# Will this change to a Trainium2 kernel pass its check?

The kernel runs 3 model parts in a row (loftr, citri, dsdec) on the 8 cores of one Trainium2 chip. It is written with Tile and Bass and kept as a source tree under src/, which a build step joins into one file. The check builds it, runs it in the instruction-level simulator with the race detector on, and compares the outputs with a reference. The source before the change passes.

## The change

~~~diff
--- a/src/citri/down.py
+++ b/src/citri/down.py
@@ -49,21 +49,22 @@
             nc.vector.tensor_scalar(a.psend[:, o, :], out, bias, None, OP.add).then_inc(k.dve, 1)
     late = sum(o >= 5 for o in blocks)
     return n._replace(pe=n.pe + len(blocks), act=n.act + len(blocks) - late, dve=n.dve + late)
+OWN = (6, 5)
 def own(k, n, blocks):
     for o in blocks:
-        out = k.a.f32(6 + o // 4)[:, o % 4 * 128:o % 4 * 128 + 128]
+        out = k.a.f32(OWN[o // 4])[:, o % 4 * 128:o % 4 * 128 + 128]
         product(k, out, ((block(k.a.wdown, i, o), k.a.hid2[:, i, 0, 0:128]) for i in range(8)), start=o % 4 == 0, stop=False, shared=True)
     return n
-def parts(k, n):
+def parts(k, n, h):
+    a = k.a
     k.nc.tensor.wait_ge(k.pair.parts, HALF)
-    for h in range(2):
-        k.nc.tensor.matmul(k.a.f32(6 + h), k.a.ident[:], k.a.precv[:, 4 * h:4 * h + 4, :], start=False, stop=True, skip_group_check=True).then_inc(k.pe, 1)
-    return n._replace(pe=n.pe + 2)
-def gated(k, n, h, pe):
+    k.nc.tensor.matmul(a.f32(OWN[h]), a.ident[:], a.precv[:, 4 * h:4 * h + 4, :], start=False, stop=True, skip_group_check=True).then_inc(k.pe, 1)
+    return n._replace(pe=n.pe + 1)
+def gated(k, n, blocks, pe):
     a = k.a
     k.nc.vector.wait_ge(k.pe, pe)
-    for o in range(4 * h, 4 * h + 4):
-        src = a.f32(6 + h)[:, o % 4 * 128:o % 4 * 128 + 128]
+    for o in blocks:
+        src = a.f32(OWN[o // 4])[:, o % 4 * 128:o % 4 * 128 + 128]
         k.nc.vector.scalar_tensor_tensor(a.y1T[:, o, :], src, a.gl[:, 2, o:o + 1], a.y0o[:, o % 4, :], OP.mult, OP.add).then_inc(k.dve, 1)
-    return n._replace(dve=n.dve + 4)
+    return n._replace(dve=n.dve + len(blocks))
 
--- a/src/citri/out.py
+++ b/src/citri/out.py
@@ -1,7 +1,7 @@
 def turn(k, n, dve, mark):
     nc, a = k.nc, k.a
+    nc.tensor.wait_ge(k.dve, dve)
     for b in range(8):
-        nc.tensor.wait_ge(k.dve, dve - 7 + max(b, 4))
         ins = nc.tensor.transpose(a.bf(6)[:, b * 128:b * 128 + 128], a.y1T[:, b, :], a.ident[:])
     ins.then_inc(k.pe, 1)
     nc.scalar.wait_ge(k.pe, n.pe + 1)
--- a/src/citri/plan.py
+++ b/src/citri/plan.py
@@ -3,6 +3,6 @@
     "ones10 vc2 diag wdown vr3 vc3 csb cs turn ub mu2 c2 c2q rs3 pat qs qpad whose "
 )
 PAIR = (
-    "brow pat y0o gb2 h3 h3p hid2 vc2 wup wdown wsq wuk ysb lat4 lat5 rot latT3 vc3 wq3 wkv wex "
+    "brow pat y0o gb2 h3 h3p hid2 vc2 wup wdown wsq wuk ysb latT3 vc3 wq3 wkv wex "
 )
 
--- a/src/common/kernel.py
+++ b/src/common/kernel.py
@@ -7,7 +7,7 @@
 RING = 8
 SMALL = "gains taps citri dsdec edge x0 x1 loftr keys values latent bdown"
 SECTIONS = "state dense pair gate attend project mlp final"
-MARKS = "taps begun norm3 state gate kvs qs mixs os hid3 pair y0 y0r y1r h3 parts rows1 y1 out0 out1 out2 out3"
+MARKS = "taps begun begun1 norm3 state gate kvs qs mixs os hid3 pair y0 y0r y1r h3 parts rows1 y1 out0 out1 out2 out3"
 ROWS = "y0 y1 fs"
 class Kernel:
     def __init__(self, tc, ins, outs):
--- a/src/dsdec/cache.py
+++ b/src/dsdec/cache.py
@@ -28,17 +28,16 @@
             copy(k.a.latT[first + i][:, 2 * h:2 * h + 2, :].rearrange("p c s -> p (c s)"), k.a.bf(pair[h])).then_inc(sem, 1)
     m = len(banks)
     return n._replace(act=n.act + (0 if alone else m), dve=n.dve + (len(halves) * m if alone else m))
-def latents(k, n, first, banks):
-    banks = [(x, y, (k.act, n.act + left), (k.dve, n.dve + left)) for x, y, left in banks]
+def latents(k, n, first, *banks):
     return copied(k, turned(k, n, first, banks), first, banks, n.pe)
-def rotary(k, n, banks):
+def rotary(k, n, i, bank, *free):
     nc, a = k.nc, k.a
     stream.wait(nc.tensor, k, ROT)
-    for i in range(3):
-        bank = a.bf(banks[i])
-        transposes.turn(k, banks[i], ((a.rot[:, 2 * i + b, j, :], b * 512 + j * 128) for b in range(2) for j in range(4))).then_inc(k.pe, 1)
-        engine, copy, sem = ((nc.scalar, nc.scalar.copy, k.act) if i == 1 else (nc.vector, nc.vector.tensor_copy, k.dve))
-        engine.wait_ge(k.pe, n.pe + i + 1)
-        copy(a.rotT[:, 2 * i:2 * i + 2, :].rearrange("p b s -> p (b s)"), bank[0:64, :]).then_inc(sem, 1)
-    return n._replace(pe=n.pe + 3, act=n.act + 1, dve=n.dve + 2)
+    for sem, value in free:
+        nc.tensor.wait_ge(sem, value)
+    transposes.turn(k, bank, ((a.rot[:, 2 * i + b, j, :], b * 512 + j * 128) for b in range(2) for j in range(4))).then_inc(k.pe, 1)
+    engine, copy, sem = ((nc.scalar, nc.scalar.copy, k.act) if i == 1 else (nc.vector, nc.vector.tensor_copy, k.dve))
+    engine.wait_ge(k.pe, n.pe + 1)
+    copy(a.rotT[:, 2 * i:2 * i + 2, :].rearrange("p b s -> p (b s)"), a.bf(bank)[0:64, :]).then_inc(sem, 1)
+    return n._replace(pe=n.pe + 1, act=n.act + (i == 1), dve=n.dve + (i != 1))
 
--- a/src/dsdec/latent.py
+++ b/src/dsdec/latent.py
@@ -15,11 +15,11 @@
     nc.vector.tensor_tensor(a.newg[:], lat, spread(a.vc3[:, VEC["g_c"]:VEC["g_c"] + 4], 2, 6), OP.mult).then_inc(k.dve, 1)
     nc.vector.tensor_copy(a.krt[:], a.bf(0)[0:64, 24:30]).then_inc(k.dve, 1)
     return n._replace(act=n.act + 1, dve=n.dve + 2)
-def sums(k, n):
+def sums(k, n, g):
     nc, a = k.nc, k.a
-    nc.tensor.wait_ge(k.act, n.act)
+    nc.tensor.wait_ge(k.act, g.act)
     product(k, a.f32(1)[:, 0:6], ((a.ones5[:], a.lsq[:, c * 6:c * 6 + 6]) for c in range(4))).then_inc(k.pe, 1)
-    nc.tensor.wait_ge(k.dve, n.dve)
+    nc.tensor.wait_ge(k.dve, g.dve)
     nc.tensor.matmul(a.f32(2)[0:64, 0:6], a.turn[:], a.krt[:], start=True, stop=True).then_inc(k.pe, 1)
     nc.scalar.wait_ge(k.pe, n.pe + 1)
     nc.scalar.activation(out=a.lrs[:], in_=a.f32(1)[:, 0:6], func=AF.Ln, bias=a.eps[:, 1:2]).then_inc(k.act, 1)
--- a/src/dsdec/load.py
+++ b/src/dsdec/load.py
@@ -1,8 +1,8 @@
 from src.common import stream
 def cache(k, b):
     return k.a.lat[b][:], k.ins["dsdec_lat_past"][b].rearrange("(p j) c -> p j c", p=128), ()
-def columns_of(k, tile, name):
-    return tile[:, :, 0:352], k.ins["dsdec_w_" + name].rearrange("(b p) c -> p b c", p=128), ()
+def columns_of(k, tile, name, *credits):
+    return stream.pieces((tile[:, :, 0:352], k.ins["dsdec_w_" + name].rearrange("(b p) c -> p b c", p=128), credits))
 def values(k, b):
     return k.a.wuv[b][:], k.ins["dsdec_w_uv"].rearrange("(b p) h e -> p b (h e)", p=128)[:, b], ()
 def keys(k):
@@ -13,12 +13,13 @@
     return stream.pieces((k.a.wq3[:], k.ins["dsdec_w_q"].rearrange("(b p) c -> p b c", p=128), ()))
 def latent(k):
     k.nc.sync.dma_start(out=k.a.wkv[:], in_=k.ins["dsdec_w_kv"].rearrange("(b p) c -> p b c", p=128)).then_inc(k.small.latent, 16)
-def second(k):
-    return [*(cache(k, b) for b in range(4, 6)), rotary(k)]
 def third(k):
-    return [*(values(k, b) for b in range(4)), (k.a.wo3[:], k.ins["dsdec_w_o"].rearrange("(b p) c -> p b c", p=128), ())]
+    return [*(cache(k, b) for b in range(4, 6)), rotary(k), *(values(k, b) for b in range(4))]
 def fourth(k):
-    return [*stream.pieces(columns_of(k, k.a.wgate, "gate")), *stream.pieces(columns_of(k, k.a.wupg, "up")), *down(k)]
+    o = k.a.wo3[:], k.ins["dsdec_w_o"].rearrange("(b p) c -> p b c", p=128), ()
+    return [o, *columns_of(k, k.a.wgate, "gate"), *down(k)]
+def up(k, pe):
+    return columns_of(k, k.a.wupg, "up", (k.pe, pe))
 def down(k):
     w = k.ins["dsdec_w_down"].rearrange("(r i) c -> i r c", r=8)
     t = k.a.wdown3[:].rearrange("p (r o) c -> p r o c", o=3)
--- a/src/dsdec/plan.py
+++ b/src/dsdec/plan.py
@@ -1,10 +1,10 @@
-LAT, WUK, WQ, ROT, WUV, WO, WGATE, WUP, WDOWN = (2, 7, 14, 15, 24, 25), 22, 17, 26, 27, 31, 32, 36, 40
+LAT, WUK, WQ, ROT, WUV, WO, WGATE, WUP, WDOWN = (2, 7, 14, 15, 24, 25), 22, 17, 26, 27, 31, 32, 39, 36
 GATE = (
-    "ident eps e2r sq sqb vc2 gl wex wuk x3f x3 x3q r3 r3c ones10 wq3 wkv qn qr turn wukT rot rotT lat4 lat5 latT4 latT5 wuv0 wuv1 wuv2 wuv3 wo3 wdown hid2 precv y0o y1T "
+    "ident eps e2r sq sqb vc2 gl wex wuk x3f x3 x3q r3 r3c ones10 wq3 wkv qn qr turn wukT rot rotT lat4 lat5 latT4 latT5 wuv0 wuv1 wuv2 wuv3 wdown hid2 "
 )
 ATTEND = (
-    "ones5 ident eps qall qpad kvall latn lsq newg lrs vc3 krt turn latT0 latT1 latT2 latT3 latT4 latT5 rotT newT P smx sown snew dg PT whose pn PTn lat0 lat1 lat2 lat3 lat4 lat5 ctxT wuv0 wuv1 wuv2 "
-    "wuv3 wgate wupg wdown3 fall "
+    "wdown hid2 precv gl y0o y1T ones5 ident eps qall qpad kvall latn lsq newg lrs vc3 krt turn latT0 latT1 latT2 latT3 latT4 latT5 rotT newT P smx sown snew dg PT whose pn PTn lat0 lat1 lat2 lat3 lat4 lat5 ctxT wuv0 wuv1 wuv2 "
+    "wuv3 wo3 wgate wupg wdown3 fall "
 )
 PROJECT = (
     "ones5 wo3 mixall "
--- a/src/dsdec/scores.py
+++ b/src/dsdec/scores.py
@@ -1,6 +1,6 @@
 from src.common.gemm import product
 from src.common.ops import AX, OP
-BANKS, NEW = (4, 6), 5
+BANKS, NEW = (4, 7), 3
 def pack(k, n):
     for h, (copy, sem) in enumerate(((k.nc.vector.tensor_copy, k.dve), (k.nc.scalar.copy, k.act))):
         src = k.a.qall[:].rearrange("p r (c h) b -> p h c b r", h=2)[:, h]
--- a/src/dsdec/vectors.py
+++ b/src/dsdec/vectors.py
@@ -34,7 +34,8 @@
         for i in range(3):
             k.nc.vector.memset(a.whose[32 * i:32 * i + 32, t, 3 * t + i:3 * t + i + 1], 1.0).then_inc(k.dve, 1)
     return n._replace(dve=n.dve + 7, pool=n.pool + 2)
-def pad(k, n, w):
+def pad(k, n, w, pe=0):
+    k.nc.gpsimd.wait_ge(k.pe, pe)
     k.nc.gpsimd.memset(w[:, :, 352:384], 0.0).then_inc(k.pool, 1)
     return n._replace(pool=n.pool + 1)
 def gains(k, n, w, first, width, *ready):
--- a/src/schedule.py
+++ b/src/schedule.py
@@ -126,7 +126,6 @@
         stream.behind(k, 1)
         stream.run(k, plan2.WSQ, [load2.squeeze(k), load3.keys(k), load2.excite(k)])
         load3.latent(k)
-        stream.run(k, plan3.LAT[4], load3.second(k))
         n = up.run(k, n, False, free=[before - 3 + b for b in range(4)], between=down.rows(k, n, before))
         n = cache.copied(k, n._replace(pe=n.pe + 1), 3, two, pe)
         n = gate.sums(k, n, k.mark.gate)
@@ -139,57 +138,62 @@
     return n
 def third(k, n):
     a = k.a
-    with section(k, "gate", "01234567", plan3.GATE, ("kvs", 1, "kvs"), ("qs", 2, "qs y1r")):
+    with section(k, "gate", "0123456", plan3.GATE, ("kvs", 1, "kvs"), ("qs", 2, "qs")):
         stream.behind(k, 2)
-        stream.run(k, plan3.WUV, load3.third(k))
+        stream.run(k, plan3.LAT[4], load3.third(k))
         t = cache.turn_keys(k, n, 5)
         n = gate.excite(k, t, lambda n: cache.copy_keys(k, n, 5, t.pe))
         n = down.own(k, n, range(4))
         n = gate.forward(k, n)
         n = q = query3.project(k, n)
         n = query3.absorb(k, n, q, k.mark.qs, k.mark.kvs)
-        n = w = down.parts(k, down.own(k, n, range(4, 8)))
-        n = down.gated(k, n, 0, w.pe - 1)
-        k.nc.tensor.wait_ge(k.mark.qs, 2)
-        k.nc.tensor.wait_ge(k.mark.kvs, 1)
-        n = cache.rotary(k, n, (1, 2, 3))
-        n = g = down.gated(k, n, 1, w.pe)
-        n = cache.latents(k, n, 4, ((4, 0, 0), (5, 1, 0)))
-        n = out2.turn(k, n, g.dve, k.mark.y1r)
+        n = r = cache.rotary(k, n, 0, 2)
+        n = cache.rotary(k, n, 1, 0, (k.act, q.act))
+        n = cache.latents(k, n, 4, (5, 1, (k.mark.qs, 2), (k.mark.qs, 2)))
+        n = cache.latents(k, n, 5, (3, 2, (k.mark.kvs, 1), (k.dve, r.dve)))
+        n = cache.rotary(k, n, 2, 4)
         close(k, n, "gate")
     return n
 def fourth(k, n):
-    with section(k, "attend", "01234567", plan3.ATTEND, ("mixs", 1, "mixs")):
+    with section(k, "attend", "01234567", plan3.ATTEND, ("mixs", 1, "mixs"), ("begun1", 1, "y1r")):
+        k.nc.gpsimd.nop().then_inc(k.mark.begun1, 1)
         stream.behind(k, 3)
-        stream.run(k, plan3.WGATE, load3.fourth(k))
+        stream.run(k, plan3.WO, load3.fourth(k))
         t = latent.turn(k, n)
         n = p = scores.pack(k, t)
         n = final.blank(k, n)
-        n = vectors.pad(k, vectors.pad(k, n, k.a.wgate), k.a.wupg)
+        n = vectors.pad(k, n, k.a.wgate)
+        n = y = down.parts(k, down.own(k, n, range(4, 6)), 0)
+        n = down.gated(k, n, range(2), y.pe)
         n = g = latent.gains(k, n, t.pe)
+        n = down.gated(k, n, range(2, 4), y.pe)
         k.nc.tensor.wait_ge(k.act, p.act)
         k.nc.tensor.wait_ge(k.dve, p.dve)
         n = scores.past(k, n, 0, range(2))
-        n = key = latent.sums(k, n)
+        n = key = latent.sums(k, n, g)
         n = u = scores.past(k, n, 0, range(2, 5))
         n = weights.maximum(k, n, 0, u.pe)
         n = scores.new(k, n, key.dve)
         n = b = weights.bias(k, n, 0)
         n = e = weights.powers(k, n, 0, b.dve)
         n = v = scores.past(k, n, 1, range(5))
+        n = down.own(k, n, range(6, 8))
+        n = y = down.parts(k, n, 1)
+        stream.run(k, plan3.WUP, load3.up(k, y.pe))
+        n = vectors.pad(k, n, k.a.wupg, y.pe)
         n = f = weights.factors(k, n, 0, e.act)
         n = c = weights.turn(k, n, 0, f.dve)
         n = weights.maximum(k, n, 1, v.pe)
         n = b = weights.bias(k, n, 1)
         n = x = latent.back(k, n, key.dve)
-        consts.warm(k, 7, 8)
+        n = y = down.gated(k, n, range(4, 8), y.pe)
         n = e = weights.powers(k, n, 1, b.dve)
+        n = out2.turn(k, n, y.dve, k.mark.y1r)
         n = context.context(k, n, 0, (0, 1), ((k.act, c.act), (k.dve, x.dve)))
         n = f = weights.factors(k, n, 1, e.act)
         n = c = weights.turn(k, n, 1, f.dve)
         n = context.context(k, n, 0, (2, 3), ())
         n = context.context(k, n, 1, range(4), ((k.dve, c.dve),))
-        consts.warm(k, 7, 4)
         n = context.copies(k, n, n.pe)
         n = context.mix(k, n, k.mark.mixs)
         consts.warm(k, 3, 24)
@@ -210,20 +214,20 @@
     n = third(k, n)
     query3.scatter(k)
     stream.release(k)
+    n = fourth(k, n)
     with solo(k, "rows1", k.y1[:, :], a.y1r[:]):
         rows.send(k, (out2.places(k, k.y1), k.far.y1, k.sent.y1, ((k.mark.y1r, 1),)))
         k.nc.gpsimd.nop().then_inc(k.mark.rows1, 1)
     k.tc.no_sync_barrier()
-    n = fourth(k, n)
-    with solo(k, "y0", k.y0[:, :], a.y0r[:]):
-        rows.landed(k, k.y0, k.far.y0, pieces[0], out.places(k, k.y0), k.own.y0, (k.mark.y0r, 1), k.mark.y0)
-    rows.store(k, k.y0[:, :], k.outs[0][:, :])
     oproj3.gather_mix(k)
     with section(k, "project", "34", plan3.PROJECT, ("os", 1, "os")):
         n = oproj3.oproj(k, n, k.mark.os)
         consts.warm(k, 3, 32)
         close(k, n, "project")
-    oproj3.gather_o(k)
+    with solo(k, "y0", k.y0[:, :], a.y0r[:]):
+        rows.landed(k, k.y0, k.far.y0, pieces[0], out.places(k, k.y0), k.own.y0, (k.mark.y0r, 1), k.mark.y0)
+    sent = oproj3.gather_o(k)
+    rows.store(k, k.y0[:, :], k.outs[0][:, :], sent)
     with section(k, "mlp", "2356", plan3.MLP, ("hid3", 1, "hid3")):
         consts.warm(k, 6, 16)
         n = mlp3.norm(k, n)
~~~

## Review

The change moves the lat4, lat5 and rot loads, the second half of the down projection and the y1 turn between sections. What do the lines of src/schedule.py from 80 on, beginning before the pair section, show of the calls in the pair and gate sections?

~~~text
$ cat -n src/schedule.py | sed -n '80,158p'
80	            return cache.turned(k, n, 1, late[1])
81	        n = mlp.norm(k, n, *between(k, 0, (3, 4, (k.act, 0), (k.act, 0))), more)
82	        n = mlp.up(k, n)
83	        n = cache.copied(k, n, 1, late[1], late[0], alone=True)
84	        vectors.vectors(k)
85	        n = vectors.turn(k, n)
86	        n = mlp.down(k, n)
87	        stream.run(k, plan2.WUP, [*load2.up(k), *(load3.cache(k, b) for b in range(2, 4))])
88	        stream.run(k, plan2.WDOWN, [load2.down(k, o.pe), *load3.queries(k)])
89	        down.bias(k)
90	        n, ready = conv.edges(k, n)
91	        n = load2.columns(k, vectors.columns(k, n, 2), 3)
92	        n = conv.run(k, n, ready)
93	        c = n.pe
94	        n = norm2.bias(k, vectors.blank(k, n))
95	        k.nc.gpsimd.nop().then_inc(k.mark.begun, 1)
96	        pe, one, two = [], ((6, 4, (k.act, 0), (k.act, n.act + 6)),), []
97	        def fill(i, n):
98	            pe.append(n.pe)
99	            if i == 0:
100	                return out.copy(k, out.turn(k, n), n.pe + 2, (0,))
101	            if i == 1:
102	                return cache.turned(k, n, 2, one)
103	            if i == 2:
104	                n = cache.copied(k, n, 2, one, pe[1], alone=True, halves=(0,))
105	                two.append((7, 6, (k.act, 0), (k.dve, n.dve)))
106	                return n
107	            k.nc.scalar.wait_ge(k.act, n.act)
108	            k.nc.scalar.nop().then_inc(k.mark.norm3, 1)
109	            k.nc.scalar.preload_act_table_set("gelu_apprx_tanh_and_others")
110	            return out.copy(k, cache.turned(k, n, 3, two), pe[0] + 2, (1, 2))
111	        n = norm2.run(k, n, c, fill)
112	        k.nc.vector.wait_ge(k.dve, n.dve)
113	        k.nc.vector.nop().then_inc(k.mark.h3, 1)
114	        h3 = n.dve
115	        n = cache.copied(k, n, 2, one, pe[1], alone=True, halves=(1,))
116	        k.nc.scalar.wait_ge(k.act, n.act)
117	        k.nc.scalar.nop().then_inc(k.mark.y0r, 1)
118	        close(k, n, "dense")
119	    k.tc.no_sync_barrier()
120	    return n, h3, pe[3], two
121	def half(k, n, dve, pe, two):
122	    with section(k, "pair", "012367", plan2.PAIR, ("gate", 3, "e2s psend", "45")):
123	        n = up.run(k, n, True, dve)
124	        n = vectors.gains(k, n, k.a.wq3, 0, 384, *(stream.landed(k, plan3.WQ + i) for i in range(stream.PIECES)))
125	        before = n.act
126	        stream.behind(k, 1)
127	        stream.run(k, plan2.WSQ, [load2.squeeze(k), load3.keys(k), load2.excite(k)])
128	        load3.latent(k)
129	        stream.run(k, plan3.LAT[4], load3.second(k))
130	        n = up.run(k, n, False, free=[before - 3 + b for b in range(4)], between=down.rows(k, n, before))
131	        n = cache.copied(k, n._replace(pe=n.pe + 1), 3, two, pe)
132	        n = gate.sums(k, n, k.mark.gate)
133	        m, act = n, n.act
134	        n = down.partial(k, n, range(1), act)
135	        n = gate.squeeze(k, n, k.mark.gate)
136	        n = vectors.gains(k, n, k.a.wkv, 0, 72, (k.small.latent, 16))
137	        n = down.partial(k, n, range(1, 8), act)
138	        close(k, n, "pair")
139	    return n
140	def third(k, n):
141	    a = k.a
142	    with section(k, "gate", "01234567", plan3.GATE, ("kvs", 1, "kvs"), ("qs", 2, "qs y1r")):
143	        stream.behind(k, 2)
144	        stream.run(k, plan3.WUV, load3.third(k))
145	        t = cache.turn_keys(k, n, 5)
146	        n = gate.excite(k, t, lambda n: cache.copy_keys(k, n, 5, t.pe))
147	        n = down.own(k, n, range(4))
148	        n = gate.forward(k, n)
149	        n = q = query3.project(k, n)
150	        n = query3.absorb(k, n, q, k.mark.qs, k.mark.kvs)
151	        n = w = down.parts(k, down.own(k, n, range(4, 8)))
152	        n = down.gated(k, n, 0, w.pe - 1)
153	        k.nc.tensor.wait_ge(k.mark.qs, 2)
154	        k.nc.tensor.wait_ge(k.mark.kvs, 1)
155	        n = cache.rotary(k, n, (1, 2, 3))
156	        n = g = down.gated(k, n, 1, w.pe)
157	        n = cache.latents(k, n, 4, ((4, 0, 0), (5, 1, 0)))
158	        n = out2.turn(k, n, g.dve, k.mark.y1r)
~~~

What do lines 158 to 235 of src/schedule.py show of the present attend section and of the rows, stores and gathers that follow it?

~~~text
$ cat -n src/schedule.py | sed -n '158,235p'
158	        n = out2.turn(k, n, g.dve, k.mark.y1r)
159	        close(k, n, "gate")
160	    return n
161	def fourth(k, n):
162	    with section(k, "attend", "01234567", plan3.ATTEND, ("mixs", 1, "mixs")):
163	        stream.behind(k, 3)
164	        stream.run(k, plan3.WGATE, load3.fourth(k))
165	        t = latent.turn(k, n)
166	        n = p = scores.pack(k, t)
167	        n = final.blank(k, n)
168	        n = vectors.pad(k, vectors.pad(k, n, k.a.wgate), k.a.wupg)
169	        n = g = latent.gains(k, n, t.pe)
170	        k.nc.tensor.wait_ge(k.act, p.act)
171	        k.nc.tensor.wait_ge(k.dve, p.dve)
172	        n = scores.past(k, n, 0, range(2))
173	        n = key = latent.sums(k, n)
174	        n = u = scores.past(k, n, 0, range(2, 5))
175	        n = weights.maximum(k, n, 0, u.pe)
176	        n = scores.new(k, n, key.dve)
177	        n = b = weights.bias(k, n, 0)
178	        n = e = weights.powers(k, n, 0, b.dve)
179	        n = v = scores.past(k, n, 1, range(5))
180	        n = f = weights.factors(k, n, 0, e.act)
181	        n = c = weights.turn(k, n, 0, f.dve)
182	        n = weights.maximum(k, n, 1, v.pe)
183	        n = b = weights.bias(k, n, 1)
184	        n = x = latent.back(k, n, key.dve)
185	        consts.warm(k, 7, 8)
186	        n = e = weights.powers(k, n, 1, b.dve)
187	        n = context.context(k, n, 0, (0, 1), ((k.act, c.act), (k.dve, x.dve)))
188	        n = f = weights.factors(k, n, 1, e.act)
189	        n = c = weights.turn(k, n, 1, f.dve)
190	        n = context.context(k, n, 0, (2, 3), ())
191	        n = context.context(k, n, 1, range(4), ((k.dve, c.dve),))
192	        consts.warm(k, 7, 4)
193	        n = context.copies(k, n, n.pe)
194	        n = context.mix(k, n, k.mark.mixs)
195	        consts.warm(k, 3, 24)
196	        close(k, n, "attend")
197	    return n
198	def run(k):
199	    a = k.a
200	    pieces = [len(rows.sends(places[0])) for places in (out.places(k, k.y0), out2.places(k, k.y1))]
201	    n = first(k)
202	    state.gather(k)
203	    n, *two = second(k, n)
204	    pair.norm(k, lambda arm: rows.arm_sends(k, arm, out.places(k, k.y0), k.far.y0, k.sent.y0, ((k.mark.y0r, 1),)), k.y0[:, :], a.y0r[:])
205	    stream.release(k)
206	    n = half(k, n, *two)
207	    gate.gather(k)
208	    stream.release(k)
209	    pair.parts(k, n)
210	    n = third(k, n)
211	    query3.scatter(k)
212	    stream.release(k)
213	    with solo(k, "rows1", k.y1[:, :], a.y1r[:]):
214	        rows.send(k, (out2.places(k, k.y1), k.far.y1, k.sent.y1, ((k.mark.y1r, 1),)))
215	        k.nc.gpsimd.nop().then_inc(k.mark.rows1, 1)
216	    k.tc.no_sync_barrier()
217	    n = fourth(k, n)
218	    with solo(k, "y0", k.y0[:, :], a.y0r[:]):
219	        rows.landed(k, k.y0, k.far.y0, pieces[0], out.places(k, k.y0), k.own.y0, (k.mark.y0r, 1), k.mark.y0)
220	    rows.store(k, k.y0[:, :], k.outs[0][:, :])
221	    oproj3.gather_mix(k)
222	    with section(k, "project", "34", plan3.PROJECT, ("os", 1, "os")):
223	        n = oproj3.oproj(k, n, k.mark.os)
224	        consts.warm(k, 3, 32)
225	        close(k, n, "project")
226	    oproj3.gather_o(k)
227	    with section(k, "mlp", "2356", plan3.MLP, ("hid3", 1, "hid3")):
228	        consts.warm(k, 6, 16)
229	        n = mlp3.norm(k, n)
230	        n = mlp3.gate(k, n, k.mark.hid3)
231	        consts.warm(k, 6, 24)
232	        close(k, n, "mlp")
233	    with solo(k, "y1", k.y1[:, :], a.y1r[:]):
234	        rows.landed(k, k.y1, k.far.y1, pieces[1], out2.places(k, k.y1), k.own.y1, (k.mark.y1r, 1), k.mark.y1)
235	    sent = mlp3.gather_hidden(k)
~~~

Lines 80 to 235 of src/schedule.py show stream.run with a start index and a list of loads. How does src/common/stream.py number the loads and wait for them, and what does behind do?

~~~text
$ cat -n src/common/stream.py | sed -n '1,80p'
1	from src.common.kernel import RING
2	def run(k, first, loads):
3	    sp = k.nc.sync
4	    for i, (out, src, credits) in enumerate(loads, first):
5	        if i >= RING:
6	            sp.wait_ge(k.ring[i % RING], 16 * (i // RING))
7	        for sem, value in credits:
8	            sp.wait_ge(sem, value)
9	        sp.dma_start(out=out, in_=src).then_inc(k.ring[i % RING], 16)
10	PIECES = 4
11	def pieces(load):
12	    out, src, credits = load
13	    m = out.shape[1] // PIECES
14	    return [(out[:, i * m:i * m + m], src[:, i * m:i * m + m], () if i else credits) for i in range(PIECES)]
15	def landed(k, i):
16	    return k.ring[i % RING], 16 * (i // RING + 1)
17	def wait(engine, k, i, count=1):
18	    for j in range(count):
19	        engine.wait_ge(*landed(k, i + j))
20	def release(k):
21	    k.tc.no_sync_barrier()
22	    k.nc.gpsimd.nop().then_inc(k.go, 1)
23	    k.tc.no_sync_barrier()
24	def behind(k, i):
25	    k.nc.sync.wait_ge(k.go, i)
~~~

Which files of src/ hold the tiles that the change touches, so that the placement and the reader files can be opened?

~~~text
$ grep -rnE 'lat4|lat5|wgate|wupg|precv|y0o|y1T|\bgl\b|wo3|y1r|rotT|\bident\b' src
src/citri/down.py:60:        k.nc.tensor.matmul(k.a.f32(6 + h), k.a.ident[:], k.a.precv[:, 4 * h:4 * h + 4, :], start=False, stop=True, skip_group_check=True).then_inc(k.pe, 1)
src/citri/down.py:67:        k.nc.vector.scalar_tensor_tensor(a.y1T[:, o, :], src, a.gl[:, 2, o:o + 1], a.y0o[:, o % 4, :], OP.mult, OP.add).then_inc(k.dve, 1)
src/citri/gate.py:12:    nc.gpsimd.tensor_copy(a.e2s[:, X].rearrange("p (b c) -> p b c", b=4), a.y0o[:, :, NEXT]).then_inc(mark, 1)
src/citri/gate.py:45:    nc.vector.tensor_tensor(a.gl[:, 1, :], a.f32(4)[:, 0:8], a.vc2[:, VEC["b_ex"]:VEC["b_ex"] + 8], OP.add).then_inc(k.dve, 1)
src/citri/gate.py:47:    nc.scalar.activation(out=a.gl[:, 1, :], in_=a.gl[:, 1, :], func=AF.Tanh, scale=0.5).then_inc(k.act, 1)
src/citri/gate.py:50:    nc.vector.scalar_tensor_tensor(a.gl[:, 2, :], a.gl[:, 1, :], 1.0, a.gl[:, 0, :], OP.add, OP.mult).then_inc(k.dve, 1)
src/citri/gate.py:58:    nc.vector.tensor_tensor(a.x3f[:], a.x3f[:], spread(a.gl[:, 2, :], 2, 48), OP.mult).then_inc(k.dve, 1)
src/citri/plan.py:6:    "brow pat y0o gb2 h3 h3p hid2 vc2 wup wdown wsq wuk ysb lat4 lat5 rot latT3 vc3 wq3 wkv wex "
src/citri/conv.py:20:        nc.gpsimd.tensor_copy(a.y0o[:, :, at:at + m], a.y0c[:, :, first:first + m]).then_inc(k.pool, 1)
src/citri/load.py:23:    k.nc.scalar.mul(k.a.gl[:, 0, :], k.a.vc2[:, 129:137], 0.5).then_inc(k.act, 1)
src/citri/out.py:5:        ins = nc.tensor.transpose(a.bf(6)[:, b * 128:b * 128 + 128], a.y1T[:, b, :], a.ident[:])
src/citri/out.py:8:    nc.scalar.copy(a.y1r[:], a.bf(6)).then_inc(mark, 1)
src/citri/out.py:11:    return [[(every[96 + 116 * r:212 + 116 * r, :], k.a.y1r[0:116, :]), (every[12 * r:12 * r + 12, :], k.a.y1r[116:128, :])] for r in range(8)]
src/citri/pair.py:10:    with solo(k, "parts", k.a.psend[:], k.a.precv[:]):
src/citri/pair.py:11:        exchange.to_partner(k, ((k.pair.credit, HALF), (k.act, n.act), (k.dve, n.dve)), k.a.precv[:], k.a.psend[:], k.pair.parts)
src/schedule.py:142:    with section(k, "gate", "01234567", plan3.GATE, ("kvs", 1, "kvs"), ("qs", 2, "qs y1r")):
src/schedule.py:158:        n = out2.turn(k, n, g.dve, k.mark.y1r)
src/schedule.py:168:        n = vectors.pad(k, vectors.pad(k, n, k.a.wgate), k.a.wupg)
src/schedule.py:213:    with solo(k, "rows1", k.y1[:, :], a.y1r[:]):
src/schedule.py:214:        rows.send(k, (out2.places(k, k.y1), k.far.y1, k.sent.y1, ((k.mark.y1r, 1),)))
src/schedule.py:233:    with solo(k, "y1", k.y1[:, :], a.y1r[:]):
src/schedule.py:234:        rows.landed(k, k.y1, k.far.y1, pieces[1], out2.places(k, k.y1), k.own.y1, (k.mark.y1r, 1), k.mark.y1)
src/common/arena.py:14:    ("ident", [128, 128], BF), ("ones5", [128, 128], BF), ("ones10", [128, 128], BF), ("ones11", [128, 128], BF),
src/common/arena.py:27:KEEP = [("y0c", [128, 4, 184], BF), ("y0o", [128, 4, 128], BF), ("y0r", [128, 2, 512], BF)]
src/common/arena.py:31:    ("hid2", [128, 8, 2, 132], BF), ("pat", [128, 14], BF), ("precv", [128, 8, 128], BF), ("ysb", [128, 8], BF),
src/common/arena.py:32:    ("e2s", [128, 121], BF), ("e2r", [128, 8, 121], BF), ("sq", [128, 4], F32), ("sqb", [128, 1], BF), ("gl", [128, 3, 8], F32),
src/common/arena.py:33:    ("y1T", [128, 8, 128], BF), ("y1r", [128, 1024], BF),
src/common/arena.py:40:    ("y2T", [128, 16, 48], BF), *((f"y2r{q}", [48, 512], BF) for q in range(4)), ("rotT", [64, 6, 512], BF),
src/common/arena.py:50:W1C = [("wupg", [128, 16, 384], BF)]
src/common/arena.py:54:W3B = [("wgate", [128, 16, 384], BF), ("hidall", [128, 8, 144], BF), ("fall", [128, 8, 96], BF)]
src/common/arena.py:57:DIAGB = [*((f"latT{b}", [128, 4, 512], BF) for b in range(3, 6)), ("wo3", [128, 16, 256], BF)]
src/common/consts.py:14:    nc.gpsimd.memset(a.ident[:], 0.0).then_inc(k.pool, 1)
src/common/consts.py:16:    nc.gpsimd.affine_select(out=a.ident[:], in_=a.ident[:], compare_op=OP.not_equal, fill=1.0, base=0, pattern=[[-1, 128]], channel_multiplier=1).then_inc(k.pool, 1)
src/common/transposes.py:4:        ins = k.nc.tensor.transpose(k.a.bf(bank)[0:m, at:at + n], src, k.a.ident[0:n, 0:n])
src/common/kernel.py:10:MARKS = "taps begun norm3 state gate kvs qs mixs os hid3 pair y0 y0r y1r h3 parts rows1 y1 out0 out1 out2 out3"
src/loftr/state.py:13:    product(k, out, ((a.ident[:], a.sall[:, r, :]) for r in range(8))).then_inc(k.pe, 1)
src/loftr/plan.py:3:    "ident ones5 ones10 ones11 e0 eps edge x vr1 brow vc1 xh st1 mv1 rs1 hT neg ek kk vv qT sn sd wk wv wq vr2 vr2b vr1b "
src/loftr/plan.py:6:    "ident eps e0 x edge vr1b vr2b gl lat0 lat1 lat2 lat3 latT0 latT1 latT2 wq3 sall sn sd qT neg mixT brow wo x1b ones5 mu1 c1 c1q rs2 h2 gb1 vc1 wmup hid1 wmdown y0c y0o "
src/loftr/oproj.py:12:            add(k, b, a.x[:m, t, c], a.ident[:m, :m], start=b % 2 == 0 and t == 0, cols=slice(first, first + m))
src/dsdec/mlp.py:27:    for w, load, bank in ((a.wgate, WGATE, 2), (a.wupg, WUP, 3)):
(54 lines in all)
~~~

The schedule shows cache.turn_keys, cache.rotary and cache.latents in the gate section. Which engines, waits and banks does src/dsdec/cache.py use for them?

~~~text
$ cat -n src/dsdec/cache.py | sed -n '1,50p'
1	from src.common import stream
2	from src.dsdec.plan import LAT, ROT, WUK
3	from src.common import transposes
4	def turn_keys(k, n, bank):
5	    stream.wait(k.nc.tensor, k, WUK)
6	    transposes.turn(k, bank, ((k.a.wuk[:, c, h, :], h * 512 + c * 128) for h in range(2) for c in range(4))).then_inc(k.pe, 1)
7	    return n._replace(pe=n.pe + 1)
8	def copy_keys(k, n, bank, pe):
9	    k.nc.vector.wait_ge(k.pe, pe)
10	    k.nc.vector.tensor_copy(k.a.wukT[:].rearrange("p h c -> p (h c)"), k.a.bf(bank)).then_inc(k.dve, 1)
11	    return n._replace(dve=n.dve + 1)
12	def turned(k, n, first, banks):
13	    for i, (*pair, one, two) in enumerate(banks):
14	        for h in range(2):
15	            k.nc.tensor.wait_ge(*(one, two)[h])
16	            if h == 0:
17	                stream.wait(k.nc.tensor, k, LAT[first + i])
18	            cols = [slice(128 * (2 * h + c), 128 * (2 * h + c) + 128) for c in range(2)]
19	            transposes.turn(k, pair[h], ((k.a.lat[first + i][:, j, cols[c]], c * 512 + j * 128) for c in range(2) for j in range(4))).then_inc(k.pe, 1)
20	    return n._replace(pe=n.pe + 2 * len(banks))
21	def copied(k, n, first, banks, pe, alone=False, halves=(0, 1)):
22	    nc = k.nc
23	    act, dve = (nc.scalar, nc.scalar.copy, k.act), (nc.vector, nc.vector.tensor_copy, k.dve)
24	    for i, (*pair, _, _) in enumerate(banks):
25	        for h in halves:
26	            engine, copy, sem = (dve if alone else act, dve)[h]
27	            engine.wait_ge(k.pe, pe + 2 * i + h + 1)
28	            copy(k.a.latT[first + i][:, 2 * h:2 * h + 2, :].rearrange("p c s -> p (c s)"), k.a.bf(pair[h])).then_inc(sem, 1)
29	    m = len(banks)
30	    return n._replace(act=n.act + (0 if alone else m), dve=n.dve + (len(halves) * m if alone else m))
31	def latents(k, n, first, banks):
32	    banks = [(x, y, (k.act, n.act + left), (k.dve, n.dve + left)) for x, y, left in banks]
33	    return copied(k, turned(k, n, first, banks), first, banks, n.pe)
34	def rotary(k, n, banks):
35	    nc, a = k.nc, k.a
36	    stream.wait(nc.tensor, k, ROT)
37	    for i in range(3):
38	        bank = a.bf(banks[i])
39	        transposes.turn(k, banks[i], ((a.rot[:, 2 * i + b, j, :], b * 512 + j * 128) for b in range(2) for j in range(4))).then_inc(k.pe, 1)
40	        engine, copy, sem = ((nc.scalar, nc.scalar.copy, k.act) if i == 1 else (nc.vector, nc.vector.tensor_copy, k.dve))
41	        engine.wait_ge(k.pe, n.pe + i + 1)
42	        copy(a.rotT[:, 2 * i:2 * i + 2, :].rearrange("p b s -> p (b s)"), bank[0:64, :]).then_inc(sem, 1)
43	    return n._replace(pe=n.pe + 3, act=n.act + 1, dve=n.dve + 2)
~~~

The grep in src/ pointed to src/common/arena.py for the tiles. Its lines from 41 on hold the wider tiles and the placement. At which bases do lat4, lat5, rot, wo3, wgate, wupg and wdown lie?

~~~text
$ cat -n src/common/arena.py | sed -n '41,104p'
41	]
42	PSEND = [("psend", [128, 8, 128], BF)]
43	ACT3B = [
44	    ("mixs", [128, 16, 6], BF), ("mixall", [128, 8, 96], BF), ("os", [128, 2, 48], BF), ("oall", [128, 8, 96], BF),
45	    ("xn", [128, 16, 48], F32), ("xnq", [128, 16, 48], BF), ("xg2", [128, 16, 48], BF), ("r4", [128, 48], F32),
46	    ("gt", [128, 3, 48], F32), ("tt", [128, 3, 48], F32), ("ut", [128, 3, 48], F32), ("hid3", [128, 3, 48], BF), ("fs", [128, 96], BF),
47	]
48	W1 = [("wk", [128, 4, 512], BF), ("wv", [128, 4, 512], BF), ("wq", [128, 4, 512], BF), ("wo", [128, 4, 512], BF)]
49	W1B = [("wdown", [128, 8, 1024], BF)]
50	W1C = [("wupg", [128, 16, 384], BF)]
51	W2 = [("wmup", [128, 4, 1024], BF), ("wmdown", [128, 8, 512], BF)]
52	W2B = [(f"wuv{b}", [128, 2048], BF) for b in range(4)]
53	W3 = [("wup", [128, 8, 1024], BF)]
54	W3B = [("wgate", [128, 16, 384], BF), ("hidall", [128, 8, 144], BF), ("fall", [128, 8, 96], BF)]
55	W4 = [(f"latT{b}", [128, 4, 512], BF) for b in range(3)]
56	DIAG = [("diag", [128, 8, 11, 128], BF)]
57	DIAGB = [*((f"latT{b}", [128, 4, 512], BF) for b in range(3, 6)), ("wo3", [128, 16, 256], BF)]
58	LATE = [("wdown3", [128, 24, 256], BF)]
59	OWN = [("wq3", [128, 16, 384], BF), ("wsq", [128, 8, 128], BF), ("wex", [128, 1024], BF), *((f"lat{b}", [128, 4, 512], BF) for b in range(6)),
60	       ("rot", [128, 6, 4, 64], BF),
61	       ("wkv", [128, 16, 72], BF), ("wuk", [128, 4, 2, 128], BF), ("wukT", [128, 2, 512], BF)]
62	def plan():
63	    spots, marks = {}, {}
64	    def put(mark, base, items, room=None):
65	        got, end = lay(base, *items)
66	        assert room is None or end <= base + room, (mark, end - base, room)
67	        spots.update(got)
68	        marks[mark] = end
69	        return end
70	    a = put("const", BASE, CONST)
71	    b = max(put("act1", a, ACT1), put("act3", a, ACT3))
72	    c = put("keep", b, KEEP)
73	    d = put("act2", c, ACT2)
74	    put("psend", spots["c2"][0], PSEND, 2048)
75	    put("act3b", c, ACT3B, 12832)
76	    e = put("w1", d, W1)
77	    put("w1b", d, W1B, e - d)
78	    put("w1c", d, W1C, e - d)
79	    f = put("w2", e, W2)
80	    put("w2b", e, W2B, f - e)
81	    h = put("w3", f, W3)
82	    put("w3b", f, W3B, h - f)
83	    f = put("w4", h, W4)
84	    g = put("diag", f, DIAG)
85	    put("diagb", f, DIAGB, g - f)
86	    put("own", g, OWN)
87	    put("late", g, LATE, 12288)
88	    return spots, marks
89	class Arena:
90	    def __init__(self, nc):
91	        spots, marks = plan()
92	        0 and print({k: v - BASE for k, v in marks.items()}, "room", END - BASE)
93	        self.slab = nc.alloc_sbuf_tensor("slab", [128, (END - BASE) // 2 - 64], BF)
94	        for name, (offset, shape, dtype) in spots.items():
95	            setattr(self, name, nc.alloc_sbuf_tensor_at(name, shape, dtype, offset=offset))
96	        self.lat, self.latT, self.wuv = ([getattr(self, f"{name}{b}") for b in range(count)] for name, count in (("lat", 6), ("latT", 6), ("wuv", 4)))
97	        self.y2r = [getattr(self, f"y2r{q}") for q in range(4)]
98	        self.bank = [nc.alloc_psum_tensor(f"bank{i}", [128, 512], F32) for i in range(BANKS)]
99	    def pick(self, names, banks=""):
100	        return [getattr(self, n)[:] for n in names.split()] + [self.bank[int(b)][:] for b in banks]
101	    def f32(self, i):
102	        return self.bank[i][:]
103	    def bf(self, i):
104	        return self.bank[i][:].bitcast(BF)
~~~

wupg shares the w1 base with wdown in src/common/arena.py lines 76 to 78. The grep in src/ pointed to src/citri/down.py lines 60 and 67 for precv, gl, y1T and y0o. What do the whole of own, parts, gated and partial in src/citri/down.py wait for, and where do their matmuls start a bank?

~~~text
$ cat -n src/citri/down.py | sed -n '1,70p'
1	from src.citri.config import NEXT, SUM, VEC
2	from src.citri.pair import HALF
3	from src.citri.plan import WDOWN
4	from src.common import stream
5	from src.common.gemm import block, product
6	from src.common.ops import AF, OP
7	W, BANK = 14, 5
8	def begin(k, n):
9	    a = k.a
10	    k.nc.gpsimd.memset(a.pat[:, 0:6], 1.0).then_inc(k.pool, 1)
11	    k.nc.gpsimd.memset(a.pat[:, 6:7], 128.0).then_inc(k.pool, 1)
12	    k.nc.gpsimd.memset(a.pat[:, 7:14], 0.0).then_inc(k.pool, 1)
13	    return n._replace(pool=n.pool + 3)
14	def bias(k):
15	    k.nc.sync.dma_start(out=k.a.brow[0:1, 0:2, :].rearrange("o i c -> o (i c)"), in_=k.ins["citri_b_down0"].rearrange("(o c) -> o c", o=1)).then_inc(k.small.bdown, 16)
16	def rows(k, n, act):
17	    nc, a = k.nc, k.a
18	    out = [a.f32(BANK)[:, o * W:o * W + W] for o in range(8)]
19	    def piece(i):
20	        nc.tensor.wait_ge(k.act, act + i + 1)
21	        for o in range(8):
22	            ins = nc.tensor.matmul(out[o], block(a.wdown, i, o), a.hid2[:, i, :, NEXT.start:SUM + 1:2], start=False, stop=i == 7, skip_group_check=True)
23	        return ins
24	    def between(o):
25	        if o == 0:
26	            stream.wait(nc.tensor, k, WDOWN)
27	            nc.tensor.wait_ge(k.small.bdown, 16)
28	            for i in range(8):
29	                nc.tensor.matmul(out[i], a.brow[:, i // 4, i % 4 * 128:i % 4 * 128 + 128], a.pat[:], start=i == 0, stop=False, skip_group_check=True)
30	        elif o > 1:
31	            piece(o - 2)
32	        if o == 7:
33	            piece(6)
34	            piece(7).then_inc(k.pe, 1)
35	    return between
36	def partial(k, n, blocks, act):
37	    nc, a = k.nc, k.a
38	    for i, o in enumerate(blocks):
39	        out = a.f32(o % 4)[:, 0:128]
40	        if o >= 4:
41	            nc.tensor.wait_ge(k.act, act + o - 3)
42	        product(k, out, ((block(a.wdown, i, o), a.hid2[:, i, 1, 0:128]) for i in range(8))).then_inc(k.pe, 1)
43	        at = VEC["b_down"] + o
44	        bias = a.vc2[:, at:at + 1]
45	        (nc.scalar if o < 5 else nc.vector).wait_ge(k.pe, n.pe + i + 1)
46	        if o < 5:
47	            nc.scalar.activation(out=a.psend[:, o, :], in_=out, func=AF.Identity, bias=bias).then_inc(k.act, 1)
48	        else:
49	            nc.vector.tensor_scalar(a.psend[:, o, :], out, bias, None, OP.add).then_inc(k.dve, 1)
50	    late = sum(o >= 5 for o in blocks)
51	    return n._replace(pe=n.pe + len(blocks), act=n.act + len(blocks) - late, dve=n.dve + late)
52	def own(k, n, blocks):
53	    for o in blocks:
54	        out = k.a.f32(6 + o // 4)[:, o % 4 * 128:o % 4 * 128 + 128]
55	        product(k, out, ((block(k.a.wdown, i, o), k.a.hid2[:, i, 0, 0:128]) for i in range(8)), start=o % 4 == 0, stop=False, shared=True)
56	    return n
57	def parts(k, n):
58	    k.nc.tensor.wait_ge(k.pair.parts, HALF)
59	    for h in range(2):
60	        k.nc.tensor.matmul(k.a.f32(6 + h), k.a.ident[:], k.a.precv[:, 4 * h:4 * h + 4, :], start=False, stop=True, skip_group_check=True).then_inc(k.pe, 1)
61	    return n._replace(pe=n.pe + 2)
62	def gated(k, n, h, pe):
63	    a = k.a
64	    k.nc.vector.wait_ge(k.pe, pe)
65	    for o in range(4 * h, 4 * h + 4):
66	        src = a.f32(6 + h)[:, o % 4 * 128:o % 4 * 128 + 128]
67	        k.nc.vector.scalar_tensor_tensor(a.y1T[:, o, :], src, a.gl[:, 2, o:o + 1], a.y0o[:, o % 4, :], OP.mult, OP.add).then_inc(k.dve, 1)
68	    return n._replace(dve=n.dve + 4)
~~~

The schedule calls query3.project and query3.absorb before the changed rotary and latents calls. Which banks, waits and marks do these functions in src/dsdec/query.py use?

~~~text
$ cat -n src/dsdec/query.py | sed -n '1,75p'
1	from src.common import exchange, stream
2	from src.common.ops import AF, OP, spread
3	from src.dsdec.plan import WQ
4	from src.common.gemm import product
5	def project(k, n):
6	    nc, a = k.nc, k.a
7	    q, r = a.f32(1)[:, 0:96], a.f32(2)[0:64, 0:96]
8	    for h in range(2):
9	        nc.scalar.wait_ge(k.dve, n.dve - 1 + h)
10	        nc.scalar.activation(out=a.x3q[:, 4 * h:4 * h + 4], in_=a.x3[:, 4 * h:4 * h + 4], func=AF.Square).then_inc(k.act, 1)
11	    stream.wait(nc.tensor, k, WQ, stream.PIECES)
12	    def heads(out, at, m):
13	        for h in range(2):
14	            c = slice(h * 192 + at, h * 192 + at + m)
15	            ready = [[(k.dve, n.dve - 1 + i // 4)] if i in (0, 4) else [] for i in range(8)]
16	            ins = product(k, out[:, h * 48:h * 48 + 48], ((a.wq3[:, i, c], a.x3[:, i, :], *ready[i]) for i in range(8)))
17	        ins.then_inc(k.pe, 1)
18	    heads(q, 0, 128)
19	    nc.tensor.wait_ge(k.act, n.act + 2)
20	    product(k, a.f32(4)[:, 0:48], ((a.ones10[:], a.x3q[:, b, :]) for b in range(8))).then_inc(k.pe, 1)
21	    product(k, a.f32(0)[0:48, 0:1], ((a.x3q[:, b, :], a.ones10[:, 0:1]) for b in range(8))).then_inc(k.pe, 1)
22	    heads(r, 128, 64)
23	    for i, (out, src, m) in enumerate(((a.r3[:], a.f32(4)[:, 0:48], 128), (a.r3c[:], a.f32(0)[0:48, 0:1], 48))):
24	        nc.scalar.wait_ge(k.pe, n.pe + i + 2)
25	        nc.scalar.activation(out=out, in_=src, func=AF.Ln, bias=a.eps[:m, 1:2]).then_inc(k.act, 1)
26	        nc.scalar.wait_ge(k.act, n.act + 2 * i + 3)
27	        nc.scalar.activation(out=out, in_=out, func=AF.Exp, scale=-0.5).then_inc(k.act, 1)
28	    for pe, (out, src) in ((1, (a.qn, q)), (4, (a.qr, r))):
29	        nc.vector.wait_ge(k.pe, n.pe + pe)
30	        nc.vector.tensor_copy(out[:].rearrange("p h t -> p (h t)"), src).then_inc(k.dve, 1)
31	    return n._replace(pe=n.pe + 4, act=n.act + 6, dve=n.dve + 2)
32	def absorb(k, n, q, mark, kvs):
33	    nc, a = k.nc, k.a
34	    nc.tensor.wait_ge(k.dve, q.dve - 1)
35	    for c in range(4):
36	        for h in range(2):
37	            at = (2 * c + h) * 48
38	            ins = nc.tensor.matmul(a.f32(5)[:, at:at + 48], a.wukT[:, h, c * 128:c * 128 + 128], a.qn[:, h, :], start=True, stop=True)
39	    ins.then_inc(k.pe, 1)
40	    nc.tensor.wait_ge(k.dve, q.dve)
41	    nc.tensor.matmul(a.f32(1)[0:64, 0:96], a.turn[:], a.qr[:].rearrange("p h t -> p (h t)"), start=True, stop=True).then_inc(k.pe, 1)
42	    nc.tensor.wait_ge(k.small.latent, 16)
43	    kv = a.f32(3)[0:48, 0:72]
44	    product(k, kv, ((a.x3[:, i, :], a.wkv[:, i, :]) for i in range(8))).then_inc(k.pe, 1)
45	    qs = a.qs[:].rearrange("p s i b -> p i s b")
46	    nc.vector.wait_ge(k.act, q.act - 2)
47	    for i, (m, first, count, bank) in enumerate(((128, 0, 8, 5), (64, 8, 2, 1))):
48	        nc.vector.wait_ge(k.pe, n.pe + i + 1)
49	        src = a.f32(bank)[0:m, 0:48 * count].rearrange("p (i s b) -> p i s b", i=count, s=8)
50	        nc.vector.tensor_tensor(qs[0:m, first:first + count], src, spread(a.r3[0:m, :].rearrange("p (s b) -> p s b", s=8), 1, count), OP.mult).then_inc(mark, 1)
51	    nc.scalar.wait_ge(k.act, q.act)
52	    nc.scalar.wait_ge(k.pe, n.pe + 3)
53	    nc.scalar.activation(out=a.kvs[:], in_=kv, func=AF.Copy, scale=a.r3c[:, 0:1]).then_inc(kvs, 1)
54	    return n._replace(pe=n.pe + 3)
55	def scatter(k):
56	    exchange.broadcast(k.tc, (k.a.kvall[:], k.a.kvs[:], dict(rearrange="R (S b) c -> S b R c")),
57	                       (k.a.qall[:].rearrange("p r i b -> p r (i b)"), k.a.qs[:].rearrange("p s i b -> p (s i b)"), dict(rearrange="R p (S f) -> S p R f")))
~~~

The schedule calls scores.pack, past and new in the attend section, and the change moves the second entry of BANKS and NEW. Which banks do lines of src/dsdec/scores.py write, and what do they wait for?

~~~text
$ cat -n src/dsdec/scores.py | sed -n '1,50p'
1	from src.common.gemm import product
2	from src.common.ops import AX, OP
3	BANKS, NEW = (4, 6), 5
4	def pack(k, n):
5	    for h, (copy, sem) in enumerate(((k.nc.vector.tensor_copy, k.dve), (k.nc.scalar.copy, k.act))):
6	        src = k.a.qall[:].rearrange("p r (c h) b -> p h c b r", h=2)[:, h]
7	        copy(k.a.qpad[:].rearrange("p c b (r h) -> p h c b r", h=2)[:, h, :, :, 0:8], src).then_inc(sem, 1)
8	    return n._replace(act=n.act + 1, dve=n.dve + 1)
9	def span(k, t):
10	    return k.a.f32(BANKS[t])[0:96, :]
11	def new_span(k, t):
12	    return k.a.snew[:, t:t + 1]
13	def past(k, n, t, parts):
14	    nc, a = k.nc, k.a
15	    for c in parts:
16	        for i in range(3):
17	            b, p = 3 * t + i, 128 if c < 4 else 64
18	            keys = a.latT[b][:, c, :] if c < 4 else a.rotT[:, b, :]
19	            ins = nc.tensor.matmul(span(k, t)[32 * i:32 * i + 32], a.qpad[0:p, c, b, :], keys, start=c == 0, stop=c == 4)
20	    if parts[-1] == 4:
21	        ins.then_inc(k.pe, 1)
22	        n = n._replace(pe=n.pe + 1)
23	    return n
24	def new(k, n, keys):
25	    nc, a = k.nc, k.a
26	    nc.tensor.wait_ge(k.dve, keys)
27	    for t in range(2):
28	        s = slice(3 * t, 3 * t + 3)
29	        pieces = [(a.qpad[0:p, c, s, :].rearrange("p b r -> p (b r)"), a.newT[0:p, c, s]) for c, p in enumerate((128, 128, 128, 128, 64))]
30	        ins = product(k, a.f32(NEW)[0:96, s], pieces)
31	    ins.then_inc(k.pe, 1)
32	    nc.vector.wait_ge(k.pe, n.pe + 1)
33	    own = a.whose[:, 0, 0:3].unsqueeze(1).broadcast_to([96, 2, 3])
34	    nc.vector.tensor_tensor(a.sown[:], a.f32(NEW)[0:96, 0:6].rearrange("p (t i) -> p t i", t=2), own, OP.mult).then_inc(k.dve, 1)
35	    nc.vector.wait_ge(k.dve, n.dve + 1)
36	    nc.vector.tensor_reduce(a.snew[:], a.sown[:], AX.X, OP.add).then_inc(k.dve, 1)
37	    return n._replace(pe=n.pe + 1, dve=n.dve + 2)
~~~

The change moves the second half of the down projection to bank 5 and scores 1 to bank 7. The schedule calls latent.turn, gains, sums and back in the attend section. Which banks, engines and waits do these functions in src/dsdec/latent.py use?

~~~text
$ cat -n src/dsdec/latent.py | sed -n '1,55p'
1	from src.common.gemm import product
2	from src.common.ops import AF, OP, spread
3	from src.common import transposes
4	from src.dsdec.config import VEC
5	def turn(k, n):
6	    kv = k.a.kvall[:].rearrange("b r c -> b (r c)")
7	    transposes.turn(k, 0, ((kv[:, c * 128:min(c * 128 + 128, 576)], c * 6) for c in range(5))).then_inc(k.pe, 1)
8	    return n._replace(pe=n.pe + 1)
9	def gains(k, n, pe):
10	    nc, a = k.nc, k.a
11	    nc.scalar.wait_ge(k.pe, pe)
12	    nc.scalar.activation(out=a.lsq[:], in_=a.bf(0)[:, 0:24], func=AF.Square).then_inc(k.act, 1)
13	    nc.vector.wait_ge(k.act, n.act + 1)
14	    lat = a.bf(0)[:, 0:24].rearrange("p (c b) -> p c b", c=4)
15	    nc.vector.tensor_tensor(a.newg[:], lat, spread(a.vc3[:, VEC["g_c"]:VEC["g_c"] + 4], 2, 6), OP.mult).then_inc(k.dve, 1)
16	    nc.vector.tensor_copy(a.krt[:], a.bf(0)[0:64, 24:30]).then_inc(k.dve, 1)
17	    return n._replace(act=n.act + 1, dve=n.dve + 2)
18	def sums(k, n):
19	    nc, a = k.nc, k.a
20	    nc.tensor.wait_ge(k.act, n.act)
21	    product(k, a.f32(1)[:, 0:6], ((a.ones5[:], a.lsq[:, c * 6:c * 6 + 6]) for c in range(4))).then_inc(k.pe, 1)
22	    nc.tensor.wait_ge(k.dve, n.dve)
23	    nc.tensor.matmul(a.f32(2)[0:64, 0:6], a.turn[:], a.krt[:], start=True, stop=True).then_inc(k.pe, 1)
24	    nc.scalar.wait_ge(k.pe, n.pe + 1)
25	    nc.scalar.activation(out=a.lrs[:], in_=a.f32(1)[:, 0:6], func=AF.Ln, bias=a.eps[:, 1:2]).then_inc(k.act, 1)
26	    nc.scalar.wait_ge(k.act, n.act + 1)
27	    nc.scalar.activation(out=a.lrs[:], in_=a.lrs[:], func=AF.Exp, scale=-0.5).then_inc(k.act, 1)
28	    nc.vector.wait_ge(k.pe, n.pe + 2)
29	    nc.vector.tensor_copy(a.newT[0:64, 4, :], a.f32(2)[0:64, 0:6]).then_inc(k.dve, 1)
30	    nc.vector.wait_ge(k.act, n.act + 2)
31	    nc.vector.tensor_tensor(a.newT[:, 0:4, :], a.newg[:], spread(a.lrs[:], 1, 4), OP.mult).then_inc(k.dve, 1)
32	    return n._replace(pe=n.pe + 2, act=n.act + 2, dve=n.dve + 2)
33	def back(k, n, dve):
34	    k.nc.tensor.wait_ge(k.dve, dve)
35	    transposes.turn(k, 3, ((k.a.newT[:, c, :], c * 128) for c in range(4))).then_inc(k.pe, 1)
36	    k.nc.vector.wait_ge(k.pe, n.pe + 1)
37	    k.nc.vector.tensor_copy(k.a.latn[:], k.a.bf(3)[0:6, 0:512]).then_inc(k.dve, 1)
38	    return n._replace(pe=n.pe + 1, dve=n.dve + 1)
~~~

The schedule calls weights.maximum, bias, powers, factors and turn in the attend section. Which banks, engines and waits do these functions in src/dsdec/weights.py use?

~~~text
$ cat -n src/dsdec/weights.py | sed -n '1,70p'
1	from src.common import softmax
2	from src.dsdec.config import SCALE
3	from src.dsdec.scores import span
4	def maximum(k, n, t, pe):
5	    return softmax.maximum(k, n, span(k, t), k.a.smx[:, t, :], pe)
6	def bias(k, n, t):
7	    return softmax.bias(k, n, k.a.snew[:, t:t + 1], k.a.smx[:, t, :], SCALE)
8	def powers(k, n, t, dve):
9	    return softmax.powers(k, n, span(k, t), k.a.P[:, t, :], k.a.snew[:, t:t + 1], k.a.smx[:, t, :], SCALE, dve)
10	def factors(k, n, t, act):
11	    a = k.a
12	    return softmax.factors(k, n, a.smx[:, t, :], act, (a.dg[:, t, :], a.ident[0:96, 0:96]), (a.pn[:, t, :], a.whose[:, t, :]))
13	def turn(k, n, t, dve):
14	    nc, a = k.nc, k.a
15	    bank = a.f32(2 + t)
16	    nc.tensor.wait_ge(k.dve, dve)
17	    for j in range(4):
18	        nc.tensor.matmul(bank[:, j * 96:j * 96 + 96], a.P[:, t, j * 128:j * 128 + 128], a.dg[:, t, :], start=True, stop=True)
19	    nc.tensor.matmul(bank[0:6, 384:480], a.pn[:, t, :], a.ident[0:96, 0:96], start=True, stop=True).then_inc(k.pe, 1)
20	    engine, copy, sem = ((nc.scalar, nc.scalar.copy, k.act), (nc.vector, nc.vector.tensor_copy, k.dve))[t]
21	    engine.wait_ge(k.pe, n.pe + 1)
22	    copy(a.PT[:, t].rearrange("p j c -> p (j c)"), bank[:, 0:384]).then_inc(sem, 1)
23	    copy(a.PTn[:, t, :], bank[0:6, 384:480]).then_inc(sem, 1)
24	    return n._replace(pe=n.pe + 1, **({"dve": n.dve + 2} if t else {"act": n.act + 2}))
~~~

src/dsdec/weights.py delegates to softmax for maximum, bias, powers and factors. Which counters do those in src/common/softmax.py assume from n, so that inserted increments between them could shift a wait?

~~~text
$ cat -n src/common/softmax.py | sed -n '1,60p'
1	from src.common.ops import AF, AX, OP
2	def maximum(k, n, src, stats, pe):
3	    k.nc.vector.wait_ge(k.pe, pe)
4	    k.nc.vector.reduce_max(stats[:, 0:1], src, AX.X).then_inc(k.dve, 1)
5	    return n._replace(dve=n.dve + 1)
6	def bias(k, n, apart, stats, scale):
7	    k.nc.vector.wait_ge(k.dve, n.dve)
8	    k.nc.vector.tensor_scalar(stats[:, 1:2], stats[:, 0:1], apart, -scale, OP.max, OP.mult).then_inc(k.dve, 1)
9	    return n._replace(dve=n.dve + 1)
10	def powers(k, n, src, out, apart, stats, scale, dve):
11	    act = k.nc.scalar
12	    act.wait_ge(k.dve, dve)
13	    act.activation(out=out, in_=src, func=AF.Exp, scale=scale, bias=stats[:, 1:2], accum_out=stats[:, 2:3]).then_inc(k.act, 1)
14	    act.activation(out=stats[:, 3:4], in_=apart, func=AF.Exp, scale=scale, bias=stats[:, 1:2]).then_inc(k.act, 1)
15	    return n._replace(act=n.act + 2)
16	def factors(k, n, stats, act, diagonal, own):
17	    v = k.nc.vector
18	    v.wait_ge(k.act, act)
19	    v.tensor_tensor(stats[:, 4:5], stats[:, 2:3], stats[:, 3:4], OP.add).then_inc(k.dve, 1)
20	    v.wait_ge(k.dve, n.dve + 1)
21	    v.reciprocal(stats[:, 5:6], stats[:, 4:5]).then_inc(k.dve, 1)
22	    v.wait_ge(k.dve, n.dve + 2)
23	    v.tensor_scalar(diagonal[0], diagonal[1], stats[:, 5:6], None, OP.mult).then_inc(k.dve, 1)
24	    v.tensor_scalar(own[0], own[1], stats[:, 5:6], stats[:, 3:4], OP.mult, OP.mult).then_inc(k.dve, 1)
25	    return n._replace(dve=n.dve + 4)
~~~

The softmax lines count from n as given. Bank, memory, count and queue hazards were worked through on printed lines and came out ordered. Does the check on the changed kernel agree?

## Verdict

1. The change moves output blocks 4 to 7, the y1 turn and the y1 send into or behind attend, and the lat4, lat5 and rot loads into gate.
2. Memory: wupg starts at the base of wdown (arena.py 76 to 78). Before, the section boundary separated them. Now the WUP load and the wupg memset wait for the pe of parts(1), which follows the last own on PE.
3. Banks: bank 6 holds blocks 0 to 3 until gated; turn waits for the last gated. Bank 5 is free of scores because NEW is 3. Bank 3: weights.turn waits for factors, after sown. Bank 7 holds scores 1; its warm calls are gone.
4. Gate banks: bank 2 waits in absorb for q.dve, bank 0 for q.act, 5 and 1 for qs 2, 3 for kvs, 2 again for r.dve, and 4 follows q.act.
5. Counts: sums takes g; softmax counts from n. Ring entries 24 to 42 are issued in order and match the plan.
6. Queues: every added wait above zero that was read names an earlier increment (the pad of wgate waits for 0); partner parts leave before gate.
7. The heaviest risk is wupg over wdown; the PE order and y.pe close it.

Forecast: passes.

## The check

~~~text
tile_stack_loftr_citri_dsdec.py: 49 modules, 1743 lines
Relative error of output 0 in the simulator: 2.839e-03
Relative error of output 1 in the simulator: 3.354e-03
Relative error of output 2 in the simulator: 4.728e-03
1 passed
~~~

## What the pass rests on

The check passed, with the three outputs at relative errors 2.839e-03, 3.354e-03 and 4.728e-03, which agrees with the verdict. The heaviest risk was wupg over wdown. Does the kernel still pass when the WUP load on the SP queue no longer waits for the pe of parts(1), while the pad of wupg keeps its wait?

The credit (k.pe, pe) in up of src/dsdec/load.py holds the WUP loads on SP until parts(1) has ended on PE, which follows own(range(6, 8)), the last read of wdown in own. wupg starts at the base of wdown (arena.py 76 to 78), and both tiles now live in attend. Without the credit the four loads have no wait of their own but the one for their ring slots, so they can write over wdown with nothing ordering them against the PE reads in attend.

~~~diff
--- a/src/dsdec/load.py
+++ b/src/dsdec/load.py
@@ -19,7 +19,7 @@
     o = k.a.wo3[:], k.ins["dsdec_w_o"].rearrange("(b p) c -> p b c", p=128), ()
     return [o, *columns_of(k, k.a.wgate, "gate"), *down(k)]
 def up(k, pe):
-    return columns_of(k, k.a.wupg, "up", (k.pe, pe))
+    return columns_of(k, k.a.wupg, "up")
 def down(k):
     w = k.ins["dsdec_w_down"].rearrange("(r i) c -> i r c", r=8)
     t = k.a.wdown3[:].rearrange("p (r o) c -> p r o c", o=3)
~~~

The run likely fails with a RaceCondition between a WUP load into wupg and the PE reads of wdown in own; otherwise it fails with a conflicting read of wdown against wupg.

~~~text
tile_stack_loftr_citri_dsdec.py: 49 modules, 1743 lines
E   concourse.bass_interp.WorkerRaceCondition: Worker process crashed during simulation: 1 (exit code 1), 2 (exit code 1), 3 (exit code 1), 4 (exit code 1), 5 (exit code 1), 6 (exit code 1), 8 (exit code 1)
E   Worker 1 raised bass_rust.RaceCondition: Single-core race (core 0)
E   READ(timed_kernel/wdown_211) without proper synchronization with prior op WRITE(timed_kernel/wupg_212) that updates ring7 to 80, but this READ only waited on ring7 >= 48. The prior op is SDMA packets on HWDGE queue of SP (qSPDynamicHW) engines 0,1,2,3,4,5,6,7,8,9,10,11,12,13,14,15 (#66 on engine 0).
E   Prior Instruction I-4757 :  SP DMACopy wait:S[ring7]>=64 out=[dt.bfloat16@timed_kernel/wupg_212_set:[[6144, 128], [384, 4], [1, 352]]] in=[dt.bfloat16@dsdec_w_up_set:[[352, 128], [45056, 4], [1, 352]]] queue=qSPDynamicHW mode=Copy oob_is_err=True cce_op=AluOpType.bypass single_packet=False ant_dge_precooked=True  update:S[ring7]+=16 layer=timed_kernel
E   Current Instruction I-4640 :  PE Matmult out=[dt.float32@bank5_set:[[512, 128], [1, 128]]] in=[dt.bfloat16@timed_kernel/hid2_182_set:[[2112, 128], [1, 128]], dt.bfloat16@timed_kernel/wdown_211_set+512:[[8192, 128], [1, 128]]] start_tensor_calc=True stop_tensor_calc=False tile_size=(128, 128) tile_position=(0, 0)  layer=timed_kernel
E   Prior WRITE AP: PhysicalAccessPattern(ap=[[6144, 128], [384, 4], [1, 352]], offset=0, dtype=dt.bfloat16, dynamic_ap_info=None, memref='timed_kernel/wupg_212', memsetref='timed_kernel/wupg_212_set', shape_register=None, bass_ap=None)
E   Current READ AP: PhysicalAccessPattern(ap=[[8192, 128], [1, 128]], offset=512, dtype=dt.bfloat16, dynamic_ap_info=None, memref='timed_kernel/wdown_211', memsetref='timed_kernel/wdown_211_set', shape_register=None, bass_ap=None)
E   Shadow view of prior WRITE:1563
E   Shadow view of current READ:1158
E   Prior Instruction Traceback:
E     File "test_sim_stack_loftr_citri_dsdec.py", line 1161, in test_tile_stack_loftr_citri_dsdec
E       _rtest()
E     File "test_sim_stack_loftr_citri_dsdec.py", line 867, in test_tile_stack_loftr_citri_dsdec
E       _ret = tile_stack_loftr_citri_dsdec_kernel(tc, ins, outs)
E     File "src/main.py:9, in tile_stack_loftr_citri_dsdec_kernel
E       schedule__run(common_kernel__Kernel(tc, ins, outs))
E     File "src/schedule.py:217, in schedule__run
E       n = schedule__fourth(k, n)
E     File "src/schedule.py:182, in schedule__fourth
E       common_stream__run(k, dsdec_plan__WUP, dsdec_load__up(k, y.pe))
E     File "src/common/stream.py:9, in common_stream__run
E       sp.dma_start(out=out, in_=src).then_inc(k.ring[i % common_kernel__RING], 16)
E   Current Instruction Traceback:
E     File "test_sim_stack_loftr_citri_dsdec.py", line 1161, in test_tile_stack_loftr_citri_dsdec
E       _rtest()
E     File "test_sim_stack_loftr_citri_dsdec.py", line 867, in test_tile_stack_loftr_citri_dsdec
E       _ret = tile_stack_loftr_citri_dsdec_kernel(tc, ins, outs)
E     File "src/main.py:9, in tile_stack_loftr_citri_dsdec_kernel
E       schedule__run(common_kernel__Kernel(tc, ins, outs))
E     File "src/schedule.py:217, in schedule__run
E       n = schedule__fourth(k, n)
E     File "src/schedule.py:166, in schedule__fourth
E       n = y = citri_down__parts(k, citri_down__own(k, n, range(4, 6)), 0)
E     File "src/citri/down.py:56, in citri_down__own
E       common_gemm__product(k, out, ((common_gemm__block(k.a.wdown, i, o), k.a.hid2[:, i, 0, 0:128]) for i in range(8)), start=o % 4 == 0, stop=False, shared=True)
E     File "src/common/gemm.py:6, in common_gemm__product
E       ins = k.nc.tensor.matmul(out, w, x, start=start and i == 0, stop=stop and i == len(pieces) - 1, skip_group_check=shared)
E   caused by RuntimeError: in instruction I-4640: OpDebugInfo(OpDebugInfoData { op_name: None, tensorizer_id: None, filename: Some("tile_stack_loftr_citri_dsdec.py"), lineno: Some(172), bass_funcname: Some("common_gemm__product"), kernel_name: Some("test_tile_stack_loftr_citri_dsdec:timed_kernel"), 
E   (The other workers' errors are in this exception's `raised`, and on stderr.)
1 failed
~~~

## Why

In src/common/arena.py wupg and wdown start at the same base, and the change has both in attend: own still reads wdown on PE there, and SP loads wupg. In src/dsdec/load.py the credit (k.pe, pe) makes SP wait for the increment of parts(1), issued on PE after own(range(6, 8)). With just that credit removed, the run ended in a RaceCondition on core 0: own(range(4, 6)) read wdown without synchronization with the write to wupg that updates ring7 to 80. The runs do not isolate the bank choices, the counts or the moved y0 and y1 steps. Here the overlap held with the wupg load issued in a later section than the last wdown reads (the source before) or behind a k.pe increment issued after them (the change), and failed with neither.

Read before the verdict: src/schedule.py:80-158, src/schedule.py:158-235, src/common/stream.py:1-80, src/dsdec/cache.py:1-50, src/common/arena.py:41-104, src/citri/down.py:1-70, src/dsdec/query.py:1-75, src/dsdec/scores.py:1-50, src/dsdec/latent.py:1-55, src/dsdec/weights.py:1-70, src/common/softmax.py:1-60.
